# Will this change to a Trainium2 kernel pass its check?

The kernel runs 3 model parts in a row (nomic, lumina, bloom560) on the 8 cores of one Trainium2 chip. It is written with Tile and Bass and kept as a source tree under src/, which a build step joins into one file. The check builds it, runs it in the instruction-level simulator with the race detector on, and compares the outputs with a reference. The source before the change passes.

## The change

~~~diff
--- a/src/bloom/first.py
+++ b/src/bloom/first.py
@@ -2,7 +2,7 @@
 from src.common.names import ADD, MUL, X
 from src.lumina.mod import mod
 def part(k, o, products, ready):
-    return k.dve.do([ready], k.nc.vector.tensor_copy, k.at("b_part0")[:, o, :], products[:, 0, 0:16])
+    return k.dve.do([ready], k.nc.vector.tensor_copy, k.at("b_part0")[:, o : o + 2, :], products[:, :, 0, 0:16])
 def x(k):
     nc, dve = k.nc, k.dve
     flat = k.at("b_part0")[:].rearrange("p b t -> p (b t)")
--- a/src/common/exchange.py
+++ b/src/common/exchange.py
@@ -29,7 +29,7 @@
         self.cc.wait_inc(sem, inc, acquire=[out])
     def send_to_first(self, name, src, store=None):
         (out, sem), n = self._out_and_sem(name), src.shape[0]
-        for arm in self.k.tc.SwitchCoreId([EngineType.Pool, EngineType.SP], n=ARMS):
+        for arm in self.k.tc.SwitchCoreId([EngineType.Pool, EngineType.SP, EngineType.Activation], n=ARMS):
             rank = arm.logical % CORES
             if rank == 0:
                 self.cc.wait_inc(sem, sum(_mask(arm, r).bit_count() for r in range(1, CORES)), acquire=[out])
--- a/src/common/plan.py
+++ b/src/common/plan.py
@@ -2,14 +2,13 @@
 from src.common.arena import SLAB, Buffer, end, pack
 from src.common.names import BF, F32
 from src.lumina import plan as lumina
-from src.lumina.config import PARTS
 from src.nomic import plan as nomic
 SLOTS, KEPT = 28, range(10, 21)
 def whole():
     const = pack(0, ("ident", (128, 128), BF), ("ones", (128, 128), BF), ("rows", (128, 128), BF), ("table", (128, 128), F32), ("eps", (128, 2), F32))
     kept = lumina.persist(end(const))
     folded = lumina.folded(end(kept))
-    over = pack(end(kept), ("l_sum0", (128, 8, 12 * PARTS[0]), BF), ("l_rows0", (PARTS[0], 1536), BF))
+    over = pack(end(kept), ("l_sum0", (128, 8, 384), BF), ("l_rows0", (32, 1536), BF))
     recv1 = pack(end(folded), ("l_zs", (128, 8, 768), BF), ("n_recv", (96, 8, 160), BF))
     recv2 = pack(
         end(folded), ("b_x16s", (128, 8, 128), F32), ("b_px", (128, 8, 128), F32), ("b_every", (128, 8, 16), BF), ("l_mix", (128, 8, 192), BF), ("b_parts", (128, 8, 128), F32),
@@ -23,11 +22,11 @@
     second = lumina.work(heads["qT"].at, end(heads))
     low = bloom.persist(end(second))
     third = {**bloom.work(end(low))}
-    sum1 = pack(end(third), ("l_sum1", (128, 8, 12 * PARTS[1]), BF))
-    h = pack(ring[f"ring{KEPT.stop}"].at, ("l_recv", (128, 8, 192), BF), *((f"l_h2_{q}", (128, 8, 12 * n), BF) for q, n in enumerate(PARTS)))
+    sum1 = pack(end(third), ("l_sum1", (128, 8, 384), BF))
+    h = pack(ring[f"ring{KEPT.stop}"].at, ("l_recv", (128, 8, 192), BF), *((f"l_h2_{q}", (128, 8, 384), BF) for q in range(4)))
     n_w = {"n_w": Buffer(folded["l_w"].at, [128, 3, 6, 192], BF)}
-    rows = {f"l_rows{q}": Buffer(recv2[n].at, [PARTS[q], 1536], BF) for q, n in ((1, "l_mix"), (2, "b_px"), (3, "b_x16s"))}
-    late = {f"l_sum{q}": Buffer(h[f"l_h2_{3 - q}"].at, [128, 8, 12 * PARTS[q]], BF) for q in (2, 3)}
+    rows = {f"l_rows{q}": Buffer(recv2[n].at, [32, 1536], BF) for q, n in ((1, "l_mix"), (2, "b_px"), (3, "b_x16s"))}
+    late = {f"l_sum{q}": Buffer(h[f"l_h2_{q - 2}"].at, [128, 8, 384], BF) for q in (2, 3)}
     assert end(over) <= end(folded) and end(first) <= ring["ring0"].at and end(h) <= SLAB
     assert end(sum1) <= ring[f"ring{KEPT.start}"].at, f"{end(sum1)} past slot {KEPT.start} at {ring[f'ring{KEPT.start}'].at}"
     parts = [const, kept, folded, over, recv1, recv2, heads, first, second, low, third, sum1, ring, h, late, n_w, rows]
--- a/src/lumina/config.py
+++ b/src/lumina/config.py
@@ -17,6 +17,4 @@
 ITEMS = ((0, 0, 2), (0, 2, 5), (0, 5, 8), (1, 0, 4), (1, 4, 8), (2, 0, 4), (2, 4, 6), (2, 6, 8))
 OWN = 128
 EPS = 1e-6
-PARTS = (24, 40, 40, 24)
-STARTS = (0, 24, 64, 104)
 
--- a/src/lumina/ffn.py
+++ b/src/lumina/ffn.py
@@ -1,6 +1,6 @@
 from src.bloom import first
 from src.common.names import ADD, BF, MUL, TANH
-from src.lumina.config import FB, KB, PARTS, STARTS
+from src.lumina.config import FB, KB
 from src.lumina.mod import mod
 def take(k):
     units = {n: [k.stream.take(f"l_{n}", *([None] if n == "down" else [])) for _ in range(3)] for n in ("gate", "up", "down")}
@@ -8,70 +8,70 @@
     k.t["l_gate"], k.t["l_up"] = (lambda b, f, n=n: units[n][b // 4][:, b % 4, f * 128 : f * 128 + 128] for n in ("gate", "up"))
     k.t["l_down"] = lambda b, o: units["down"][o // 4][:, b, o % 4 * 128 : o % 4 * 128 + 128]
 def hidden(k, q, side):
-    nc, pe, act, dve, w = k.nc, k.pe, k.act, k.dve, 8 * PARTS[q]
+    nc, pe, act, dve = k.nc, k.pe, k.act, k.dve
     x, hid = k.at(f"l_h2_{q}")[:].rearrange("p r (b j) -> p b r j", b=KB), k.at(f"l_hid{q % 2}")
-    hid_free = k.t.get(f"l_hid_free{q % 2}")
+    act_free = k.t.get(f"l_hid_free{q % 2}")
     for f in range(FB):
         i = f % 2
         banks, done = (4 + i, 6 + i), []
-        tanh, silu = (k.at(f"l_{n}{i}")[:, 0:w] for n in ("tanh", "silu"))
-        for bank, weights in zip(banks, (k.t["l_gate"], k.t["l_up"])):
-            ps = k.bank(bank)[:, 0:w]
+        tanh, silu = k.at(f"l_tanh{i}"), k.at(f"l_silu{i}")
+        for bank, w in zip(banks, (k.t["l_gate"], k.t["l_up"])):
+            ps = k.bank(bank)[:, 0:256]
             pe.wait(k.free[bank])
             for b in range(KB):
-                inst = nc.tensor.matmul(ps, weights(b, f), x[:, b], start=b == 0, stop=b == KB - 1)
+                inst = nc.tensor.matmul(ps, w(b, f), x[:, b], start=b == 0, stop=b == KB - 1)
             done.append(pe.tick(inst))
             if bank == banks[0]:
-                t = act.do([done[0], k.t.get(f"l_tanh{i}")], nc.scalar.activation, tanh, ps, TANH, scale=0.5)
-                s = k.free[bank] = k.t[f"l_tanh{i}"] = dve.do([t], nc.vector.scalar_tensor_tensor, silu, tanh, 1.0, ps, ADD, MUL)
+                t = act.do([done[0], k.t.get(f"l_tanh{i}")], nc.scalar.activation, tanh[:], ps, TANH, scale=0.5)
+                s = k.free[bank] = k.t[f"l_tanh{i}"] = dve.do([t], nc.vector.scalar_tensor_tensor, silu[:], tanh[:], 1.0, ps, ADD, MUL)
             next(side, None)
         if (q, f) == (3, FB - 1):
             for unit in k.t["l_units"]["gate"] + k.t["l_units"]["up"]:
                 k.stream.release(unit, done[1])
-        k.free[banks[1]] = k.t["l_hid"] = dve.do([s, done[1], hid_free], nc.vector.scalar_tensor_tensor, hid[:, f, 0:w], silu, 0.5, ps, MUL, MUL)
-def product(k, q):
-    n = PARTS[q]
-    return k.at(f"l_part{q % 2}")[:, 0 : 8 * KB * n].rearrange("p (r b j) -> p r b j", r=8, b=KB)
+        k.free[banks[1]] = k.t["l_hid"] = dve.do([s, done[1], act_free], nc.vector.scalar_tensor_tensor, hid[:, f, :], silu[:], 0.5, ps, MUL, MUL)
 def down(k, q, side):
-    nc, pe, act, w = k.nc, k.pe, k.act, 8 * PARTS[q]
-    out, hid = product(k, q), k.at(f"l_hid{q % 2}")
+    nc, pe, act = k.nc, k.pe, k.act
+    part, hid = k.at(f"l_part{q % 2}"), k.at(f"l_hid{q % 2}")
     pe.wait(k.t["l_hid"], *(unit.ready for unit in k.t["l_units"]["down"]))
-    for o in range(KB):
-        bank = 4 + o % 4
+    for o in range(0, KB, 2):
+        bank = 4 + o // 2 % 4
         pe.wait(k.free[bank])
-        for b in range(FB):
-            inst = nc.tensor.matmul(k.bank(bank)[:, 0:w], k.t["l_down"](b, o), hid[:, b, 0:w], start=b == 0, stop=b == FB - 1)
+        for i in range(2):
+            for b in range(FB):
+                inst = nc.tensor.matmul(k.bank(bank)[:, 256 * i : 256 * i + 256], k.t["l_down"](b, o + i), hid[:, b, :], start=b == 0, stop=b == FB - 1)
         done = pe.tick(inst)
-        src = k.bank(bank)[:, 0:w].rearrange("p (r j) -> p r j", r=8)
+        src = k.bank(bank).rearrange("p (o r j) -> p o r j", o=2, r=8)
         taken = first.part(k, o, src, done) if q == 0 and o < 8 else None
-        k.free[bank] = act.do([done, taken], nc.scalar.copy, out[:, :, o, :], src)
+        k.free[bank] = act.do([done, taken], nc.scalar.copy, part[:, :, o : o + 2, :].rearrange("p r o j -> p o r j"), src)
         next(side, None)
     k.t[f"l_hid_free{q % 2}"] = done
 def rows(k, q, pe_bank=None):
-    nc, pe, act, dve, n = k.nc, k.pe, k.act, k.dve, PARTS[q]
-    parts, x = k.at(f"l_sum{q}"), k.at("l_res")[:, :, STARTS[q] : STARTS[q] + n]
-    y, yT = (k.at(f"l_{name}{q % 2}")[:, :, 0:n] for name in ("y", "yT"))
+    nc, pe, act, dve = k.nc, k.pe, k.act, k.dve
+    parts, yT, x = k.at(f"l_sum{q}"), k.at(f"l_yT{q % 2}"), k.at("l_res")[:, :, 32 * q : 32 * q + 32]
     bank = pe_bank or 3
     if pe_bank:
-        total = k.bank(bank)[:, 0 : KB * n]
+        total = k.bank(bank)[:, 0:384]
         pe.wait(k.free[bank])
         for r in range(8):
             inst = nc.tensor.matmul(total, k.ident, parts[:, r, :], start=r == 0, stop=r == 7)
         done = pe.tick(inst)
     else:
-        total = k.at("l_s")[:, 0 : KB * n]
-        for r in range(1, 8):
-            done = dve.do([dve.now], nc.vector.tensor_tensor, total, parts[:, 0, :] if r == 1 else total, parts[:, r, :], ADD)
+        s = k.at("l_s")
+        total = s[:, 0, :]
+        for n in range(4):
+            dve.do([], nc.vector.tensor_tensor, s[:, n, :], parts[:, n, :], parts[:, n + 4, :], ADD)
             yield
-    gate = mod(k, 5).unsqueeze(2).to_broadcast([128, KB, n])
-    free = [k.free[bank], k.t.get(f"l_y{q % 2}")]
-    k.free[bank] = done = dve.do([done, *free], nc.vector.tensor_tensor, y, total.rearrange("p (b j) -> p b j", b=KB), gate, MUL)
+        for n, m in ((0, 2), (1, 3), (0, 1)):
+            done = dve.do([dve.now], nc.vector.tensor_tensor, s[:, n, :], s[:, n, :], s[:, m, :], ADD)
+            yield
+    gate = mod(k, 5).unsqueeze(2).to_broadcast([128, KB, 32])
+    k.free[bank] = done = dve.do([done, k.free[bank], k.t.get(f"l_y{q % 2}")], nc.vector.tensor_tensor, k.at(f"l_y{q % 2}")[:], total.rearrange("p (b j) -> p b j", b=KB), gate, MUL)
     yield
-    ready = k.t[f"l_y{q % 2}"] = dve.do([done, k.t.get(f"l_yT{q % 2}")], nc.vector.tensor_tensor, yT, y, x, ADD)
+    ready = k.t[f"l_y{q % 2}"] = dve.do([done, k.t.get(f"l_yT{q % 2}")], nc.vector.tensor_tensor, yT[:], k.at(f"l_y{q % 2}")[:], x, ADD)
     yield
     for half in range(2):
         yield
-        ps = k.bank(bank, BF)[0:n, 0:768]
+        ps = k.bank(bank, BF)[0:32, 0:768]
         pe.wait(ready, k.free[bank])
         for i in range(6):
             inst = nc.tensor.transpose(ps[:, 128 * i : 128 * i + 128], yT[:, 6 * half + i, :], k.ident)
--- a/src/lumina/oproj.py
+++ b/src/lumina/oproj.py
@@ -3,7 +3,7 @@
 from src.common.names import ADD, BF, MUL
 from src.common.norm import Norm
 from src.common.warm import warm
-from src.lumina.config import EPS, KB, OWN, PARTS, STARTS
+from src.lumina.config import EPS, KB, OWN
 from src.lumina.mod import mod
 def transpose_mix(k):
     nc, pe = k.nc, k.pe
@@ -44,11 +44,11 @@
     norm.center(ready)
     k.act.do([], nc.scalar.copy, k.at("b_x16")[:], x[:, 0:8, 0:16])
     k.t["l_r"] = norm.rstd()
-def part(k, q):
-    nc, dve, n = k.nc, k.dve, PARTS[q]
-    cols, spread = slice(STARTS[q], STARTS[q] + n), lambda ap: ap.unsqueeze(2).to_broadcast([128, KB, n])
+def quarter(k, q):
+    nc, dve = k.nc, k.dve
+    cols, spread = slice(32 * q, 32 * q + 32), lambda ap: ap.unsqueeze(2).to_broadcast([128, KB, 32])
     c = k.at("l_c")[:, :, cols]
-    done = dve.do([k.t["l_r"]], nc.vector.tensor_tensor, c, c, k.at("l_r")[:, cols].unsqueeze(1).to_broadcast([128, KB, n]), MUL)
+    done = dve.do([k.t["l_r"]], nc.vector.tensor_tensor, c, c, k.at("l_r")[:, cols].unsqueeze(1).to_broadcast([128, KB, 32]), MUL)
     done = dve.do([done], nc.vector.tensor_tensor, c, c, spread(k.at("l_scale")[:, 1, :]), MUL)
     dve.do([done], nc.vector.tensor_tensor, k.at(f"l_h{q}")[:], c, spread(mod(k, 3)), ADD)
 
--- a/src/lumina/plan.py
+++ b/src/lumina/plan.py
@@ -1,7 +1,7 @@
 from src.common.arena import end, pack
 from src.common.names import BF, F32
 from src.common.stream import matrix
-from src.lumina.config import KB, KT, OWN, PARTS
+from src.lumina.config import KB, KT, OWN
 def persist(at):
     return pack(
         at, ("l_cond", (128, 2, 12), F32), ("l_c12", (128, 12), BF), ("l_own", (128, 9), F32), ("l_mod", (128, 8, 9), F32), ("l_scale", (128, 2, 12), F32),
@@ -17,17 +17,16 @@
             ("raw", (128, 6, 64), BF), ("ra", (128, 6, 64), BF), ("rb", (128, 6, 64), BF), ("rot", (128, 6, 64), BF),
             ("sqh", (128, 6, 64), BF), ("ss", (128, 6), F32), ("lnh", (128, 6), F32), ("rs", (128, 6), F32))),
     )
-    most = max(PARTS)
     attn = pack(at, ("l_pT0", (128, KT, 512), BF), ("l_pT1", (128, KT, 512), BF), ("b_keys", (128, 16, 2, 4, 64), BF))
     tail = pack(
-        heads, ("l_res", (128, KB, OWN), F32), *((f"l_h{q}", (128, KB, n), BF) for q, n in enumerate(PARTS)), ("l_c", (128, KB, OWN), F32),
-        *((f"l_{n}{i}", (128, 8 * most), F32) for i in range(2) for n in ("tanh", "silu")), *((f"l_hid{i}", (128, 4, 8 * most), BF) for i in range(2)),
+        heads, ("l_res", (128, KB, OWN), F32), *((f"l_h{q}", (128, KB, 32), BF) for q in range(4)), ("l_c", (128, KB, OWN), F32),
+        *((f"l_{n}{i}", (128, 256), F32) for i in range(2) for n in ("tanh", "silu")), *((f"l_hid{i}", (128, 4, 256), BF) for i in range(2)),
     )
     over = {**pack(tail["l_tanh0"].at, ("l_mT", (128, KB, OWN), BF), ("l_sq", (128, KB, OWN), BF)), **pack(tail["l_h0"].at, ("l_xb", (128, KB, OWN), BF))}
     assert tail["l_hid1"].end <= attn["b_keys"].at and tail["l_res"].end <= at
-    down = pack(attn["b_keys"].at, *((f"l_part{i}", (128, 8 * KB * most), BF) for i in range(2)))
-    last = pack(tail["l_c"].at, *((f"l_y{i}", (128, KB, most), F32) for i in range(2)), *((f"l_yT{i}", (128, KB, most), BF) for i in range(2)))
-    sums = pack(tail["l_hid1"].end, ("l_s", (128, KB * most), F32))
+    down = pack(attn["b_keys"].at, *((f"l_part{i}", (128, 8, KB, 32), BF) for i in range(2)))
+    last = pack(tail["l_c"].at, ("l_y0", (128, KB, 32), F32), ("l_y1", (128, KB, 32), F32), ("l_yT0", (128, KB, 32), BF), ("l_yT1", (128, KB, 32), BF))
+    sums = pack(tail["l_hid1"].end, ("l_s", (128, 4, KB * 32), F32))
     return {**front, **attn, **tail, **over, **down, **last, **sums}
 def loads_mod(ins):
     w = ins["lumina_w_mod"]
--- a/src/nomic/qkv.py
+++ b/src/nomic/qkv.py
@@ -2,7 +2,7 @@
 from src.common.names import BF, MUL
 from src.common.rotary import rotate
 from src.nomic.config import HEADS, KB, KT, QT
-AHEAD = 3
+AHEAD = 2
 def transpose_x(k, t):
     nc, pe = k.nc, k.pe
     x, xT = k.at("n_x0" if t < 5 else "n_x1"), k.at("n_xT")
--- a/src/schedule.py
+++ b/src/schedule.py
@@ -15,7 +15,6 @@
 from src.lumina import inputs as l_inputs
 from src.lumina import oproj as l_oproj
 from src.lumina import qkv as l_qkv
-from src.lumina.config import PARTS, STARTS
 from src.nomic import attend, ffn, inputs, oproj, output, qkv
 def nomic(k, ex):
     with section(k, "nomic_qkv"):
@@ -69,7 +68,7 @@
         l_oproj.run(k)
     for q in range(4):
         with section(k, f"lumina_h{q}"):
-            l_oproj.part(k, q)
+            l_oproj.quarter(k, q)
         ex.send(f"h2_{q}", k.at(f"l_h{q}")[:].rearrange("p b j -> p (b j)"))
     ex.send("x16", k.at("b_x16")[:].rearrange("p b t -> p (b t)"))
     with section(k, "bloom_keys"):
@@ -88,30 +87,27 @@
         l_ffn.hidden(k, 0, iter(()))
         l_ffn.down(k, 0, iter(()))
     ex.send("b_part0", k.at("b_part0")[:].rearrange("p b t -> p (b t)"))
-    ex.send("sum0", flat(k, 0))
-    side = after(9, b_attend.steps(k))
+    ex.send("sum0", flat(k.at("l_part0")))
+    side = after(8, b_attend.steps(k))
     with section(k, "lumina_ffn1"):
         l_ffn.hidden(k, 1, side)
         l_ffn.down(k, 1, side)
-    ex.send("sum1", flat(k, 1))
+    ex.send("sum1", flat(k.at("l_part1")))
     ex.next_group()
-    rows = l_ffn.rows(k, 0)
-    with section(k, "lumina_hidden2"):
+    with section(k, "lumina_ffn2"):
+        rows = l_ffn.rows(k, 0)
         l_ffn.hidden(k, 2, both(side, rows))
-        for _ in side:
+        l_ffn.down(k, 2, both(side, rows))
+        for _ in both(side, rows):
             pass
     ex.send("b_mix", k.at("b_mix")[:])
-    with section(k, "lumina_down2"):
-        l_ffn.down(k, 2, rows)
-        for _ in rows:
-            pass
-    ex.send("sum2", flat(k, 2))
+    ex.send("sum2", flat(k.at("l_part0")))
     send_y1(k, ex, 0, [])
     with section(k, "lumina_ffn3"):
-        side = both(l_ffn.rows(k, 1), after(14, b_ffn.steps(k)), after(20, l_ffn.rows(k, 2)))
+        side = both(l_ffn.rows(k, 1), after(12, l_ffn.rows(k, 2)), after(9, b_ffn.steps(k)))
         l_ffn.hidden(k, 3, side)
         l_ffn.down(k, 3, side)
-    ex.send("sum3", flat(k, 3))
+    ex.send("sum3", flat(k.at("l_part1")))
     send_y1(k, ex, 1, [0, 1])
     with section(k, "bloom_parts"):
         for _ in side:
@@ -126,15 +122,18 @@
     with section(k, "bloom_final"):
         final.run(k)
     k.nc.scalar.dma_start(k.outs[2][:, :], k.at("b_y2")[:])
-def flat(k, q):
-    return l_ffn.product(k, q).rearrange("p r b j -> p r (b j)")
-def place(k, q):
-    half, j = divmod(STARTS[q], 64)
-    return k.outs[1][:, :].rearrange("(h r j) c -> h r j c", h=2, r=8)[half, :, j : j + PARTS[q], :]
+def flat(part):
+    return part[:].rearrange("p r b j -> p r (b j)")
+def quarter(k, q):
+    return k.outs[1][:, :].rearrange("(h r j) c -> h r j c", h=2, r=8)[q // 2, :, q % 2 * 32 : q % 2 * 32 + 32, :]
 def send_y1(k, ex, q, stores):
     rows = lambda i: ex.outs[f"y1_{i}"].rearrange("(r j) c -> r j c", r=8)[1:]
-    k.nc.scalar.dma_start(place(k, q)[0], k.at(f"l_rows{q}")[:])
-    ex.send_to_first(f"y1_{q}", k.at(f"l_rows{q}")[:], lambda: [k.nc.sync.dma_start(place(k, i)[1:], rows(i)) for i in stores])
+    k.nc.scalar.dma_start(quarter(k, q)[0], k.at(f"l_rows{q}")[:])
+    def store():
+        for i in stores:
+            for engine, cut in ((k.nc.sync, slice(0, 4)), (k.nc.scalar, slice(4, 7))):
+                engine.dma_start(quarter(k, i)[1:][cut], rows(i)[cut])
+    ex.send_to_first(f"y1_{q}", k.at(f"l_rows{q}")[:], store)
 def store_own_y0(k):
     out, y0 = k.outs[0], k.at("n_y0")
     for h in range(2):
@@ -148,7 +147,7 @@
 def run(tc, ins, outs):
     nc = tc.nc
     base = (nc.sbuf_base + 31) // 32 * 32
-    dram = {name: nc.dram_tensor(name, [n, 1536], BF) for name, n in (("y0_rows", 640), *((f"y1_rows{q}", 8 * n) for q, n in enumerate(PARTS)))}
+    dram = {name: nc.dram_tensor(name, [n, 1536], BF) for name, n in (("y0_rows", 640), *((f"y1_rows{q}", 256) for q in range(4)))}
     with nc.sbuf_tensor("slab", [128, SLAB // 2], BF), tc.manual_schedule():
         k = Core(tc, ins, outs, base, whole())
         k.stream.add(*loads(ins))
~~~

## Review

The change replaces the uneven PARTS by four quarters of 32 and moves sections in src/schedule.py. Which sections and sends does src/schedule.py hold in lines 1 to 80 before the change, and in what order?

~~~text
$ cat -n src/schedule.py | sed -n '1,80p'
1	from src.bloom import attend as b_attend
2	from src.bloom import cache, final, setup
3	from src.bloom import ffn as b_ffn
4	from src.common import consts, heads
5	from src.common.arena import SLAB
6	from src.common.core import Core
7	from src.common.exchange import Exchange
8	from src.common.names import BF
9	from src.common.plan import loads, whole
10	from src.common.section import section
11	from src.common.warm import warm
12	from src.lumina import attend as l_attend
13	from src.lumina import ffn as l_ffn
14	from src.lumina import fold, mod, z
15	from src.lumina import inputs as l_inputs
16	from src.lumina import oproj as l_oproj
17	from src.lumina import qkv as l_qkv
18	from src.lumina.config import PARTS, STARTS
19	from src.nomic import attend, ffn, inputs, oproj, output, qkv
20	def nomic(k, ex):
21	    with section(k, "nomic_qkv"):
22	        inputs.load_weights(k)
23	        inputs.load(k)
24	        k.nc.scalar.preload_act_table_set(k.EXP_LN)
25	        consts.fill(k)
26	        consts.load(k)
27	        heads.fill(k)
28	        k.stream.feed()
29	        warm(k, 7, 14)
30	        qkv.run(k)
31	        consts.table(k, 4)
32	        mod.silu(k)
33	        k.nc.scalar.preload_act_table_set(k.EXP_LN)
34	        fold.fill(k)
35	    with section(k, "nomic_attention"):
36	        attend.run(k)
37	    ex.send("n_mix", k.at("n_send")[:])
38	    with section(k, "modulation"):
39	        mod.product(k, 5)
40	    ex.send("mod", k.at("l_own")[:])
41	    with section(k, "nomic_tail"):
42	        heads.clear_max(k)
43	        warm(k, 7, 8)
44	        oproj.run(k)
45	        ffn.run(k)
46	        k.nc.scalar.preload_act_table_set(k.EXP_LN)
47	        z.run(k)
48	    ex.send("z", k.at("l_z")[:].rearrange("p b c -> p (b c)"))
49	    with section(k, "nomic_rows"):
50	        l_inputs.load(k)
51	        fold.bias(k, 6)
52	        l_inputs.tables(k)
53	        output.run(k)
54	        warm(k, 7, 22)
55	    store_own_y0(k)
56	def lumina(k, ex):
57	    with section(k, "lumina_qkv"):
58	        l_qkv.run(k)
59	    ex.send_to_first("y0", k.at("n_y0")[:].rearrange("p h c -> p (h c)"), lambda: store_y0(k, ex))
60	    ex.next_group()
61	    with section(k, "lumina_attention"):
62	        setup.load(k)
63	        setup.constants(k)
64	        cache.load(k)
65	        l_attend.run(k)
66	    ex.send("l_mix", k.at("l_mix")[:])
67	    with section(k, "lumina_oproj"):
68	        setup.run(k, 1)
69	        l_oproj.run(k)
70	    for q in range(4):
71	        with section(k, f"lumina_h{q}"):
72	            l_oproj.part(k, q)
73	        ex.send(f"h2_{q}", k.at(f"l_h{q}")[:].rearrange("p b j -> p (b j)"))
74	    ex.send("x16", k.at("b_x16")[:].rearrange("p b t -> p (b t)"))
75	    with section(k, "bloom_keys"):
76	        cache.keys(k, range(8, 16), 2, act_only=True)
77	        warm(k, 4, 20)
78	def after(n, side):
79	    for _ in range(n):
80	        yield
~~~

Lines 1 to 80 showed the sections up to bloom_keys and the sends of h2_0 to h2_3. What do the remaining lines do with the side iterators, the sends of sum0 to sum3, and send_y1 before the change?

~~~text
$ cat -n src/schedule.py | sed -n '78,157p'
78	def after(n, side):
79	    for _ in range(n):
80	        yield
81	    yield from side
82	def both(*sides):
83	    while [side for side in sides if next(side, side) is not side]:
84	        yield
85	def lumina_ffn_and_bloom(k, ex):
86	    with section(k, "lumina_ffn0"):
87	        l_ffn.take(k)
88	        l_ffn.hidden(k, 0, iter(()))
89	        l_ffn.down(k, 0, iter(()))
90	    ex.send("b_part0", k.at("b_part0")[:].rearrange("p b t -> p (b t)"))
91	    ex.send("sum0", flat(k, 0))
92	    side = after(9, b_attend.steps(k))
93	    with section(k, "lumina_ffn1"):
94	        l_ffn.hidden(k, 1, side)
95	        l_ffn.down(k, 1, side)
96	    ex.send("sum1", flat(k, 1))
97	    ex.next_group()
98	    rows = l_ffn.rows(k, 0)
99	    with section(k, "lumina_hidden2"):
100	        l_ffn.hidden(k, 2, both(side, rows))
101	        for _ in side:
102	            pass
103	    ex.send("b_mix", k.at("b_mix")[:])
104	    with section(k, "lumina_down2"):
105	        l_ffn.down(k, 2, rows)
106	        for _ in rows:
107	            pass
108	    ex.send("sum2", flat(k, 2))
109	    send_y1(k, ex, 0, [])
110	    with section(k, "lumina_ffn3"):
111	        side = both(l_ffn.rows(k, 1), after(14, b_ffn.steps(k)), after(20, l_ffn.rows(k, 2)))
112	        l_ffn.hidden(k, 3, side)
113	        l_ffn.down(k, 3, side)
114	    ex.send("sum3", flat(k, 3))
115	    send_y1(k, ex, 1, [0, 1])
116	    with section(k, "bloom_parts"):
117	        for _ in side:
118	            pass
119	    ex.send("b_parts", k.at("b_part")[:])
120	    send_y1(k, ex, 2, [2])
121	    with section(k, "lumina_rows3"):
122	        warm(k, 4, 8)
123	        for _ in l_ffn.rows(k, 3, 3):
124	            pass
125	    send_y1(k, ex, 3, [3])
126	    with section(k, "bloom_final"):
127	        final.run(k)
128	    k.nc.scalar.dma_start(k.outs[2][:, :], k.at("b_y2")[:])
129	def flat(k, q):
130	    return l_ffn.product(k, q).rearrange("p r b j -> p r (b j)")
131	def place(k, q):
132	    half, j = divmod(STARTS[q], 64)
133	    return k.outs[1][:, :].rearrange("(h r j) c -> h r j c", h=2, r=8)[half, :, j : j + PARTS[q], :]
134	def send_y1(k, ex, q, stores):
135	    rows = lambda i: ex.outs[f"y1_{i}"].rearrange("(r j) c -> r j c", r=8)[1:]
136	    k.nc.scalar.dma_start(place(k, q)[0], k.at(f"l_rows{q}")[:])
137	    ex.send_to_first(f"y1_{q}", k.at(f"l_rows{q}")[:], lambda: [k.nc.sync.dma_start(place(k, i)[1:], rows(i)) for i in stores])
138	def store_own_y0(k):
139	    out, y0 = k.outs[0], k.at("n_y0")
140	    for h in range(2):
141	        k.nc.scalar.dma_start(out[256 + 512 * h : 320 + 512 * h, :], y0[0:64, h, :])
142	        k.nc.scalar.dma_start(out[128 * h : 128 * h + 16, :], y0[64:80, h, :])
143	def store_y0(k, ex):
144	    rows, out = ex.outs["y0"].rearrange("(r j) (h c) -> r j h c", r=8, h=2), k.outs[0]
145	    for h in range(2):
146	        k.nc.sync.dma_start(out[320 + 512 * h : 768 + 512 * h, :].rearrange("(r j) c -> r j c", r=7), rows[1:, 0:64, h, :])
147	        k.nc.sync.dma_start(out[128 * h + 16 : 128 * h + 128, :].rearrange("(r j) c -> r j c", r=7), rows[1:, 64:80, h, :])
148	def run(tc, ins, outs):
149	    nc = tc.nc
150	    base = (nc.sbuf_base + 31) // 32 * 32
151	    dram = {name: nc.dram_tensor(name, [n, 1536], BF) for name, n in (("y0_rows", 640), *((f"y1_rows{q}", 8 * n) for q, n in enumerate(PARTS)))}
152	    with nc.sbuf_tensor("slab", [128, SLAB // 2], BF), tc.manual_schedule():
153	        k = Core(tc, ins, outs, base, whole())
154	        k.stream.add(*loads(ins))
155	        ex = Exchange(k, dram)
156	        ex.next_group()
157	        nomic(k, ex)
~~~

The same lines 1 to 80 named Exchange, imported from src.common.exchange, whose switch the change widens to the Activation engine. How do send, send_to_first and next_group place their waits and buffers?

~~~text
$ cat -n src/common/exchange.py | sed -n '1,80p'
1	from contextlib import ExitStack
2	from concourse.libnrt import PhysicalAddress, get_dma_mask_from_physical, logical_to_physical_core_id
3	from concourse.mybir import EngineType
4	CORES = 8
5	ARMS = 256
6	ALL = [list(range(CORES))]
7	GATHER, SCATTER = ("R p c -> S p R c", "repeat"), ("R p s f -> s p R f", "rearrange")
8	FIRST = ("to core 0", None)
9	GROUPS = (
10	    {"mod": ("l_mod", GATHER), "n_mix": ("n_recv", SCATTER), "z": ("l_zs", GATHER), "y0": ("y0_rows", FIRST)},
11	    {"l_mix": ("l_recv", SCATTER), "x16": ("b_x16s", GATHER), **{f"h2_{q}": (f"l_h2_{q}", GATHER) for q in range(4)},
12	     "b_part0": ("b_px", GATHER), "sum0": ("l_sum0", SCATTER), "sum1": ("l_sum1", SCATTER)},
13	    {"b_mix": ("b_every", GATHER), "b_parts": ("b_parts", GATHER), "sum2": ("l_sum2", SCATTER), "sum3": ("l_sum3", SCATTER),
14	     **{f"y1_{q}": (f"y1_rows{q}", FIRST) for q in range(4)}},
15	)
16	class Exchange:
17	    def __init__(self, k, dram):
18	        self.k, self.dram, self.stack, self.group = k, dram, ExitStack(), -1
19	    def next_group(self):
20	        self.stack.close()
21	        self.group += 1
22	        self.transfers = GROUPS[self.group]
23	        self.outs = {name: self.dram[buf][:, :] if buf in self.dram else self.k.at(buf)[:] for name, (buf, _) in self.transfers.items()}
24	        self.cc = self.stack.enter_context(self.k.tc.collective(replica_groups=ALL, shared_outs=list(self.outs.values()), sems=len(self.outs)))
25	    def send(self, name, src):
26	        pattern, form = self.transfers[name][1]
27	        out, sem = self._out_and_sem(name)
28	        inc = self.cc.remote_dma_broadcast_einops(out, src, remote_sem=sem, **{form: pattern})
29	        self.cc.wait_inc(sem, inc, acquire=[out])
30	    def send_to_first(self, name, src, store=None):
31	        (out, sem), n = self._out_and_sem(name), src.shape[0]
32	        for arm in self.k.tc.SwitchCoreId([EngineType.Pool, EngineType.SP], n=ARMS):
33	            rank = arm.logical % CORES
34	            if rank == 0:
35	                self.cc.wait_inc(sem, sum(_mask(arm, r).bit_count() for r in range(1, CORES)), acquire=[out])
36	                if store:
37	                    store()
38	            else:
39	                to = _address(arm, 0)
40	                self.cc.remote_dma(out[n * rank : n * rank + n, :], src, remote_sem=sem, pid=to.pnc, routing_id=to.rid, dma_engine_mask=_mask(arm, rank))
41	    def _out_and_sem(self, name):
42	        return self.outs[name], self.cc.sems[list(self.transfers).index(name)]
43	    def close(self):
44	        self.stack.close()
45	def _physical(arm, rank):
46	    return logical_to_physical_core_id(arm.logical - arm.logical % CORES + rank, int(arm) // 128)
47	def _address(arm, rank):
48	    return PhysicalAddress.from_phys(_physical(arm, rank))
49	def _mask(arm, rank):
50	    return get_dma_mask_from_physical(_physical(arm, rank), _physical(arm, 0))
~~~

src/schedule.py lines 110 to 115 showed l_rows1 sent after down of part 3 with side only partly drained; src/common/exchange.py lines 32 to 40 showed the switch on Pool and SP alone. Hazards to close: l_rows1 sent before rows(1) ends; Activation DMAs that lost a wait; l_sum2, l_sum3 and l_s placement; dve overwrites of l_y and bank 3. How many yields does rows hold?

~~~text
$ cat -n src/lumina/ffn.py | sed -n '1,80p'
1	from src.bloom import first
2	from src.common.names import ADD, BF, MUL, TANH
3	from src.lumina.config import FB, KB, PARTS, STARTS
4	from src.lumina.mod import mod
5	def take(k):
6	    units = {n: [k.stream.take(f"l_{n}", *([None] if n == "down" else [])) for _ in range(3)] for n in ("gate", "up", "down")}
7	    k.t["l_units"] = units
8	    k.t["l_gate"], k.t["l_up"] = (lambda b, f, n=n: units[n][b // 4][:, b % 4, f * 128 : f * 128 + 128] for n in ("gate", "up"))
9	    k.t["l_down"] = lambda b, o: units["down"][o // 4][:, b, o % 4 * 128 : o % 4 * 128 + 128]
10	def hidden(k, q, side):
11	    nc, pe, act, dve, w = k.nc, k.pe, k.act, k.dve, 8 * PARTS[q]
12	    x, hid = k.at(f"l_h2_{q}")[:].rearrange("p r (b j) -> p b r j", b=KB), k.at(f"l_hid{q % 2}")
13	    hid_free = k.t.get(f"l_hid_free{q % 2}")
14	    for f in range(FB):
15	        i = f % 2
16	        banks, done = (4 + i, 6 + i), []
17	        tanh, silu = (k.at(f"l_{n}{i}")[:, 0:w] for n in ("tanh", "silu"))
18	        for bank, weights in zip(banks, (k.t["l_gate"], k.t["l_up"])):
19	            ps = k.bank(bank)[:, 0:w]
20	            pe.wait(k.free[bank])
21	            for b in range(KB):
22	                inst = nc.tensor.matmul(ps, weights(b, f), x[:, b], start=b == 0, stop=b == KB - 1)
23	            done.append(pe.tick(inst))
24	            if bank == banks[0]:
25	                t = act.do([done[0], k.t.get(f"l_tanh{i}")], nc.scalar.activation, tanh, ps, TANH, scale=0.5)
26	                s = k.free[bank] = k.t[f"l_tanh{i}"] = dve.do([t], nc.vector.scalar_tensor_tensor, silu, tanh, 1.0, ps, ADD, MUL)
27	            next(side, None)
28	        if (q, f) == (3, FB - 1):
29	            for unit in k.t["l_units"]["gate"] + k.t["l_units"]["up"]:
30	                k.stream.release(unit, done[1])
31	        k.free[banks[1]] = k.t["l_hid"] = dve.do([s, done[1], hid_free], nc.vector.scalar_tensor_tensor, hid[:, f, 0:w], silu, 0.5, ps, MUL, MUL)
32	def product(k, q):
33	    n = PARTS[q]
34	    return k.at(f"l_part{q % 2}")[:, 0 : 8 * KB * n].rearrange("p (r b j) -> p r b j", r=8, b=KB)
35	def down(k, q, side):
36	    nc, pe, act, w = k.nc, k.pe, k.act, 8 * PARTS[q]
37	    out, hid = product(k, q), k.at(f"l_hid{q % 2}")
38	    pe.wait(k.t["l_hid"], *(unit.ready for unit in k.t["l_units"]["down"]))
39	    for o in range(KB):
40	        bank = 4 + o % 4
41	        pe.wait(k.free[bank])
42	        for b in range(FB):
43	            inst = nc.tensor.matmul(k.bank(bank)[:, 0:w], k.t["l_down"](b, o), hid[:, b, 0:w], start=b == 0, stop=b == FB - 1)
44	        done = pe.tick(inst)
45	        src = k.bank(bank)[:, 0:w].rearrange("p (r j) -> p r j", r=8)
46	        taken = first.part(k, o, src, done) if q == 0 and o < 8 else None
47	        k.free[bank] = act.do([done, taken], nc.scalar.copy, out[:, :, o, :], src)
48	        next(side, None)
49	    k.t[f"l_hid_free{q % 2}"] = done
50	def rows(k, q, pe_bank=None):
51	    nc, pe, act, dve, n = k.nc, k.pe, k.act, k.dve, PARTS[q]
52	    parts, x = k.at(f"l_sum{q}"), k.at("l_res")[:, :, STARTS[q] : STARTS[q] + n]
53	    y, yT = (k.at(f"l_{name}{q % 2}")[:, :, 0:n] for name in ("y", "yT"))
54	    bank = pe_bank or 3
55	    if pe_bank:
56	        total = k.bank(bank)[:, 0 : KB * n]
57	        pe.wait(k.free[bank])
58	        for r in range(8):
59	            inst = nc.tensor.matmul(total, k.ident, parts[:, r, :], start=r == 0, stop=r == 7)
60	        done = pe.tick(inst)
61	    else:
62	        total = k.at("l_s")[:, 0 : KB * n]
63	        for r in range(1, 8):
64	            done = dve.do([dve.now], nc.vector.tensor_tensor, total, parts[:, 0, :] if r == 1 else total, parts[:, r, :], ADD)
65	            yield
66	    gate = mod(k, 5).unsqueeze(2).to_broadcast([128, KB, n])
67	    free = [k.free[bank], k.t.get(f"l_y{q % 2}")]
68	    k.free[bank] = done = dve.do([done, *free], nc.vector.tensor_tensor, y, total.rearrange("p (b j) -> p b j", b=KB), gate, MUL)
69	    yield
70	    ready = k.t[f"l_y{q % 2}"] = dve.do([done, k.t.get(f"l_yT{q % 2}")], nc.vector.tensor_tensor, yT, y, x, ADD)
71	    yield
72	    for half in range(2):
73	        yield
74	        ps = k.bank(bank, BF)[0:n, 0:768]
75	        pe.wait(ready, k.free[bank])
76	        for i in range(6):
77	            inst = nc.tensor.transpose(ps[:, 128 * i : 128 * i + 128], yT[:, 6 * half + i, :], k.ident)
78	        lane, copy = (act, nc.scalar.copy) if half else (dve, nc.vector.tensor_copy)
79	        k.t[f"l_yT{q % 2}"] = pe.tick(inst)
80	        ready = k.free[bank] = lane.do([k.t[f"l_yT{q % 2}"]], copy, k.at(f"l_rows{q}")[:, 768 * half : 768 * half + 768], ps)
~~~

The change replaces PARTS sizes in src/common/plan.py and swaps the homes of l_sum2 and l_sum3. Which buffers, ends and assertions does the whole plan hold before the change?

~~~text
$ cat -n src/common/plan.py | sed -n '1,60p'
1	from src.bloom import plan as bloom
2	from src.common.arena import SLAB, Buffer, end, pack
3	from src.common.names import BF, F32
4	from src.lumina import plan as lumina
5	from src.lumina.config import PARTS
6	from src.nomic import plan as nomic
7	SLOTS, KEPT = 28, range(10, 21)
8	def whole():
9	    const = pack(0, ("ident", (128, 128), BF), ("ones", (128, 128), BF), ("rows", (128, 128), BF), ("table", (128, 128), F32), ("eps", (128, 2), F32))
10	    kept = lumina.persist(end(const))
11	    folded = lumina.folded(end(kept))
12	    over = pack(end(kept), ("l_sum0", (128, 8, 12 * PARTS[0]), BF), ("l_rows0", (PARTS[0], 1536), BF))
13	    recv1 = pack(end(folded), ("l_zs", (128, 8, 768), BF), ("n_recv", (96, 8, 160), BF))
14	    recv2 = pack(
15	        end(folded), ("b_x16s", (128, 8, 128), F32), ("b_px", (128, 8, 128), F32), ("b_every", (128, 8, 16), BF), ("l_mix", (128, 8, 192), BF), ("b_parts", (128, 8, 128), F32),
16	    )
17	    heads = pack(
18	        max(end(recv1), end(recv2)), ("qT", (128, 3, 1024), BF), ("kT", (128, 3, 1280), BF), ("v", (128, 10, 3, 65), BF),
19	        *((f"{n}{i}", s, t) for i in range(2) for n, s, t in (("part", (128, 4, 3), F32), ("negm", (128, 4), BF), ("recip", (128, 4), F32))),
20	    )
21	    ring = pack(SLAB - SLOTS * 4096, *((f"ring{i}", (128, 2048), BF) for i in range(SLOTS)))
22	    first = nomic.work(end(heads))
23	    second = lumina.work(heads["qT"].at, end(heads))
24	    low = bloom.persist(end(second))
25	    third = {**bloom.work(end(low))}
26	    sum1 = pack(end(third), ("l_sum1", (128, 8, 12 * PARTS[1]), BF))
27	    h = pack(ring[f"ring{KEPT.stop}"].at, ("l_recv", (128, 8, 192), BF), *((f"l_h2_{q}", (128, 8, 12 * n), BF) for q, n in enumerate(PARTS)))
28	    n_w = {"n_w": Buffer(folded["l_w"].at, [128, 3, 6, 192], BF)}
29	    rows = {f"l_rows{q}": Buffer(recv2[n].at, [PARTS[q], 1536], BF) for q, n in ((1, "l_mix"), (2, "b_px"), (3, "b_x16s"))}
30	    late = {f"l_sum{q}": Buffer(h[f"l_h2_{3 - q}"].at, [128, 8, 12 * PARTS[q]], BF) for q in (2, 3)}
31	    assert end(over) <= end(folded) and end(first) <= ring["ring0"].at and end(h) <= SLAB
32	    assert end(sum1) <= ring[f"ring{KEPT.start}"].at, f"{end(sum1)} past slot {KEPT.start} at {ring[f'ring{KEPT.start}'].at}"
33	    parts = [const, kept, folded, over, recv1, recv2, heads, first, second, low, third, sum1, ring, h, late, n_w, rows]
34	    out = {name: b for part in parts for name, b in part.items()}
35	    assert sum(map(len, parts)) == len(out), "two buffers of one name"
36	    return out
37	def loads(ins):
38	    n_o, n_ffn = nomic.loads(ins)
39	    l_qkv, l_o, l_ffn = lumina.loads(ins)
40	    return lumina.loads_mod(ins) + n_o + n_ffn[:18] + l_qkv + n_ffn[18:], l_o + l_ffn + bloom.loads(ins)
~~~

src/common/plan.py places folded after lumina tables that were not printed yet. Which sizes do l_part, l_hid, l_y, l_yT and l_s have in src/lumina/plan.py, and what lies beside them?

~~~text
$ cat -n src/lumina/plan.py | sed -n '1,60p'
1	from src.common.arena import end, pack
2	from src.common.names import BF, F32
3	from src.common.stream import matrix
4	from src.lumina.config import KB, KT, OWN, PARTS
5	def persist(at):
6	    return pack(
7	        at, ("l_cond", (128, 2, 12), F32), ("l_c12", (128, 12), BF), ("l_own", (128, 9), F32), ("l_mod", (128, 8, 9), F32), ("l_scale", (128, 2, 12), F32),
8	        ("l_shift", (128, 12), BF), ("l_xT", (128, 6, OWN), BF), ("l_ln", (128, OWN), F32), ("l_r", (128, OWN), F32),
9	    )
10	def folded(at):
11	    return pack(at, ("l_w", (128, 6, 576), BF), ("l_wt", (128, 576), F32), ("l_bias", (128, 576), BF), ("l_ones", (128, 128), BF))
12	def work(heads, at):
13	    front = pack(
14	        at, ("l_c6", (128, 6, OWN), F32), ("l_sq6", (128, 6, OWN), BF), ("l_z", (128, 6, OWN), BF),
15	        ("l_cos", (128, KT, 32), BF), ("l_sin", (128, KT, 32), BF), ("l_gain", (128, 2, 64), BF), ("l_tabs", (128, 2, 2, KT, 64), BF),
16	        *((f"l_{n}{i}", s, t) for i in range(2) for n, s, t in (
17	            ("raw", (128, 6, 64), BF), ("ra", (128, 6, 64), BF), ("rb", (128, 6, 64), BF), ("rot", (128, 6, 64), BF),
18	            ("sqh", (128, 6, 64), BF), ("ss", (128, 6), F32), ("lnh", (128, 6), F32), ("rs", (128, 6), F32))),
19	    )
20	    most = max(PARTS)
21	    attn = pack(at, ("l_pT0", (128, KT, 512), BF), ("l_pT1", (128, KT, 512), BF), ("b_keys", (128, 16, 2, 4, 64), BF))
22	    tail = pack(
23	        heads, ("l_res", (128, KB, OWN), F32), *((f"l_h{q}", (128, KB, n), BF) for q, n in enumerate(PARTS)), ("l_c", (128, KB, OWN), F32),
24	        *((f"l_{n}{i}", (128, 8 * most), F32) for i in range(2) for n in ("tanh", "silu")), *((f"l_hid{i}", (128, 4, 8 * most), BF) for i in range(2)),
25	    )
26	    over = {**pack(tail["l_tanh0"].at, ("l_mT", (128, KB, OWN), BF), ("l_sq", (128, KB, OWN), BF)), **pack(tail["l_h0"].at, ("l_xb", (128, KB, OWN), BF))}
27	    assert tail["l_hid1"].end <= attn["b_keys"].at and tail["l_res"].end <= at
28	    down = pack(attn["b_keys"].at, *((f"l_part{i}", (128, 8 * KB * most), BF) for i in range(2)))
29	    last = pack(tail["l_c"].at, *((f"l_y{i}", (128, KB, most), F32) for i in range(2)), *((f"l_yT{i}", (128, KB, most), BF) for i in range(2)))
30	    sums = pack(tail["l_hid1"].end, ("l_s", (128, KB * most), F32))
31	    return {**front, **attn, **tail, **over, **down, **last, **sums}
32	def loads_mod(ins):
33	    w = ins["lumina_w_mod"]
34	    return [("l_wmod", (128, 4, 384), [(0, w[u * 512 : u * 512 + 512, c * 384 : c * 384 + 384])]) for c in range(3) for u in range(3)]
35	def loads(ins):
36	    qkv = []
37	    for u in range(4):
38	        rows = slice(u * 384, u * 384 + 384)
39	        qkv.append(("l_qkv", (128, 3, 576), [(192 * i, ins[f"lumina_w_{n}"][rows, :]) for i, n in enumerate("kqv")]))
40	    ffn = [unit for n in ("gate", "up", "down") for unit in matrix(f"l_{n}", ins[f"lumina_w_{n}"], 4, 512)]
41	    return qkv, matrix("l_o", ins["lumina_w_o"], 4, 512), ffn
~~~

rows(1) needs 12 advances against 8 from hidden and 6 from down in the new code. The change starts b_ffn steps at the tenth advance: which banks and tiles do those steps use?

~~~text
$ grep -rnE . src/bloom/ffn.py
1:from src.bloom.config import KB
2:from src.bloom.norm import norm
3:from src.common.linear import Weights, project
4:from src.common.names import ADD, BF, MUL, TANH
5:def product(k, name, units, bank, rhs, nk, nb, ready):
6:    ps = k.bank(bank)[:, 0 : nb * 16].rearrange("p (b t) -> p b t", b=nb)
7:    k.pe.wait(k.free[bank], *ready)
8:    per = nb // units
9:    for u in range(units):
10:        w = Weights(k, name, 1, nk, per * 128)
11:        w.take()
12:        for i in range(per):
13:            inst = project(k, ps[:, u * per + i, :], w, i * 128, rhs, nk)
14:            if nk * (i + 1) == 16 and i + 1 < per:
15:                yield
16:        done = k.pe.tick(inst)
17:        w.release(done)
18:        if u + 1 < units:
19:            yield
20:    k.t[name] = ps, done
21:def oproj(k):
22:    nc, dve = k.nc, k.dve
23:    yield from product(k, "b_o", 4, 0, lambda i: k.at("b_every")[:, i, :], 8, KB, [])
24:    (y, done), x1 = k.t["b_o"], k.at("b_x1")
25:    k.free[0] = done = dve.do([done], nc.vector.tensor_tensor, x1[:], y, k.at("b_x")[:], ADD)
26:    done = dve.do([done], nc.vector.tensor_tensor, x1[:], x1[:], k.vec("bloom560_b_o").unsqueeze(2).to_broadcast([128, KB, 16]), ADD)
27:    cast = k.act.do([done], nc.scalar.copy, k.at("b_xb")[:], x1[:])
28:    yield
29:    yield
30:    yield from norm(k, x1, k.at("b_xb"), cast, "g_m", "b_m")
31:def hidden(k):
32:    nc, dve, act = k.nc, k.dve, k.act
33:    yield from product(k, "b_up", 2, 1, lambda i: k.at("b_hT")[:, i, :], 8, 4, [k.t["b_hT"]])
34:    u, done = k.t["b_up"]
35:    pre, cube, t = (k.at(n)[:] for n in ("b_pre", "b_cube", "b_tanh"))
36:    k.free[1] = done = dve.do([done], nc.vector.tensor_tensor, pre, u, k.vec("bloom560_b_up").unsqueeze(2).to_broadcast([128, 4, 16]), ADD)
37:    done = dve.do([done], nc.vector.tensor_tensor, cube, pre, pre, MUL)
38:    done = dve.do([done], nc.vector.tensor_scalar, cube, cube, 0.044715, 1.0, MUL, ADD)
39:    done = dve.do([done], nc.vector.tensor_tensor, cube, cube, pre, MUL)
40:    done = act.do([done], nc.scalar.activation, t, cube, TANH, scale=0.7978845608028654)
(52 lines in all)
~~~

The b_attend steps also shift against rows(0). Which banks and tiles do the first steps of src/bloom/attend.py use?

~~~text
$ grep -rnE . src/bloom/attend.py
1:from src.bloom import first
2:from src.bloom.norm import norm
3:from src.common.names import ADD, BF, EXP, MAX, MUL, X
4:def project(k):
5:    nc, pe, dve, act, hT = k.nc, k.pe, k.dve, k.act, k.t["b_hT"]
6:    wide = dve.do([hT], nc.vector.tensor_copy, k.at("b_hT2")[:], k.at("b_hT")[:].unsqueeze(3).to_broadcast([128, 8, 16, 2]))
7:    qk, wv = k.stream.take("b_qk"), k.stream.take("b_v")
8:    acc = k.bank(0)[:, 0:32].rearrange("p (n t) -> p n t", n=2)
9:    pe.wait(hT, k.free[0])
10:    for n in range(2):
11:        for b in range(8):
12:            inst = nc.tensor.matmul(acc[:, n, :], qk[:, b, n * 128 : n * 128 + 128], k.at("b_hT")[:, b, :], start=b == 0, stop=b == 7)
13:    done = pe.tick(inst)
14:    k.stream.release(qk, done)
15:    q = acc[:, 0, :]
16:    for h in range(2):
17:        rows = slice(64 * h, 64 * h + 64)
18:        dve.do([done, k.t["b_zero"]], nc.vector.tensor_scalar, k.at("b_qbd")[rows, h::34], q[rows, :], k.vec("bloom560_b_q")[rows, :], None, ADD)
19:    k.t["b_q"] = k.free[0] = dve.do([], nc.vector.tensor_scalar, k.at("b_kn")[:], acc[:, 1, :], k.vec("bloom560_b_k"), None, ADD)
20:    yield
21:    acc = k.bank(1)[0:32, 0:128]
22:    pe.do([k.free[1], k.t["b_small"], wide], nc.tensor.matmul, acc, k.ones[0:1, 0:32], k.at("b_bv")[:], start=True, stop=False)
23:    for b in range(8):
24:        inst = nc.tensor.matmul(acc, k.at("b_hT2")[:, b, :, :].rearrange("p t h -> p (t h)"), wv[:, b, :], start=False, stop=b == 7)
25:    done = pe.tick(inst)
26:    k.stream.release(wv, done)
27:    k.t["b_vn"] = k.free[1] = act.do([done], nc.scalar.copy, k.at("b_vn")[:], acc)
28:    yield
29:def softmax(k):
30:    nc, pe, dve, act = k.nc, k.pe, k.dve, k.act
31:    s, sn = k.bank(2)[0:32, :], k.bank(1)[0:32, 0:1]
32:    pe.wait(k.t["b_q"], k.free[2], k.free[1])
33:    for b in range(16):
34:        lhsT = k.at("b_qbd")[:, 32 * b : 32 * b + 32]
35:        nc.tensor.matmul(s, lhsT, k.at("b_kT")[:, b, :, :], start=b == 0, stop=b == 15)
36:        inst = nc.tensor.matmul(sn, lhsT, k.at("b_kn")[:, b : b + 1], start=b == 0, stop=b == 15)
37:        if b in (5, 10):
38:            yield
39:    done = pe.tick(inst)
40:    sc, pn = k.at("b_sc"), k.at("b_pn")
(78 lines in all)
~~~

Lines 1 to 40 of src/bloom/ffn.py showed banks 0 and 1 in oproj and hidden. Which banks and tiles do the last lines use, and which steps write b_part?

~~~text
$ cat -n src/bloom/ffn.py | sed -n '38,52p'
38	    done = dve.do([done], nc.vector.tensor_scalar, cube, cube, 0.044715, 1.0, MUL, ADD)
39	    done = dve.do([done], nc.vector.tensor_tensor, cube, cube, pre, MUL)
40	    done = act.do([done], nc.scalar.activation, t, cube, TANH, scale=0.7978845608028654)
41	    done = dve.do([done], nc.vector.scalar_tensor_tensor, t, t, 1.0, pre, ADD, MUL)
42	    k.t["b_hid"] = dve.do([done], nc.vector.tensor_scalar, k.at("b_hid")[:], t, 0.5, None, MUL)
43	    yield
44	    yield
45	def down(k):
46	    yield from product(k, "b_down", 2, 0, lambda i: k.at("b_hid")[:, i, :], 4, KB, [k.t["b_hid"]])
47	    y, done = k.t["b_down"]
48	    k.free[0] = k.dve.do([done], k.nc.vector.tensor_copy, k.at("b_part")[:].rearrange("p (b t) -> p b t", b=KB), y)
49	def steps(k):
50	    yield from oproj(k)
51	    yield from hidden(k)
52	    yield from down(k)
~~~

The banks printed of src/bloom lie at 0 to 2 and those of rows at 3, so the lines printed show no bank shared with those steps. src/common/exchange.py line 32 calls SwitchCoreId with an engine list that the change widens by Activation. Which lines of lib/concourse/tile.py define the switch and wait_inc?

~~~text
$ grep -rnE 'def SwitchCoreId|switch_core_id|SwitchCoreId|def tile_critical|def wait_inc' lib/concourse/tile.py
(library or docs, not printed)
~~~

The grep of lib/concourse/tile.py pointed to wait_inc at line 727 with a remark on arms at line 756. How does wait_inc order later readers on other engines, such as a store on Activation in the same arm?

~~~text
$ cat -n lib/concourse/tile.py | sed -n '726,800p'
(library or docs, not printed)
~~~

The docstring at lib/concourse/tile.py lines 737 to 782 says of buffers that the peers wrote and that acquire= names: whatever this core reads from them or writes to them afterwards waits until the announced data has arrived. The size of l_s grows to 6144 bytes behind l_hid1, and l_part0 starts behind KT times 2048 bytes. What are KT, KB and FB in src/lumina/config.py?

~~~text
$ grep -rnE . src/lumina/config.py
1:ALL8 = ("core_a", "core_b", "hbm")
2:SHARDS = {
3:    "lumina_w_mod": (None, ALL8),
4:    "lumina_b_mod": (ALL8,),
5:    "lumina_w_q": (None, ALL8),
6:    "lumina_w_k": (None, ALL8),
7:    "lumina_w_v": (None, ALL8),
8:    "lumina_w_gate": (None, ALL8),
9:    "lumina_w_up": (None, ALL8),
10:    "lumina_w_down": (ALL8,),
11:}
12:T, D, FF = 1024, 1536, 4096
13:KB = D // 128
14:FB = 4
15:HEADS = 3
16:QT = KT = 8
17:ITEMS = ((0, 0, 2), (0, 2, 5), (0, 5, 8), (1, 0, 4), (1, 4, 8), (2, 0, 4), (2, 4, 6), (2, 6, 8))
18:OWN = 128
19:EPS = 1e-6
20:PARTS = (24, 40, 40, 24)
21:STARTS = (0, 24, 64, 104)
~~~

KT is 8, KB 12 and FB 4 (src/lumina/config.py lines 13 to 16), which closes the l_s question: from the qT start, l_s ends at 6144+3072+6144+4096+4096+6144 = 29696, while qT and kT alone put b_keys past 6144+7680+8*1024*2 = 30208. Not read: how Activation fares in the switch. Does the changed kernel pass the check?

## Verdict

1. The change makes four quarters of 32, pairs down outputs per bank, enlarges l_s, merges two sections, shifts the side steps and adds Activation to the switch.
2. Memory: l_s ends at 29696 and l_part0 starts past 30208. l_sum0 plus l_rows0 take 6144+3072 = 9216 bytes, inside folded (plan.py lines 12 and 31). l_sum2 and l_sum3 swap between l_h2_0 and l_h2_1, 6144 bytes each.
3. Unfinished l_rows1 weighs most. rows(1) needs 4+3+1+1+2 = 11 yields, so 12 advances; hidden gives 4*2 = 8 and down 12/2 = 6, so 14. It ends before send_y1 1. rows(2) gets two adds there; bloom_parts drains the rest.
4. Banks: rows uses 3, the bloom products and softmax 0 to 2, hidden and down 4 to 7. The paired groups in a bank run one after the other.
5. l_s reuse: the yT op waits for the op that read l_s (ffn.py lines 68 and 70).
6. Activation stores read buffers that the peers wrote and that wait_inc names in acquire=; this core's later reads of them wait for the arrivals (tile.py lines 739 to 741); the peers' y1 sends precede the blocked work. Likely safe.
7. Open, low weight: Activation table loads around the switch.

Forecast: passes.

## The check

~~~text
tile_stack_nomic_lumina_bloom560.py: 45 modules, 1597 lines
Relative error of output 0 in the simulator: 3.199e-03
Relative error of output 1 in the simulator: 3.839e-03
Relative error of output 2 in the simulator: 5.302e-03
1 passed
~~~

## What the pass rests on

The check passed, which settles that the changed kernel passes but not why. The choice on which it rests most is likely that rows(1) finishes inside lumina_ffn3: 12 advances needed, 14 given by 8 in hidden and 6 in down. Does a delay of three advances, which leaves its second half for bloom_parts, make the kernel fail?

The order guarded is that both halves of l_rows1 are written inside lumina_ffn3 before send_y1 1 reads them. With rows(1) delayed by three, its second half falls on advance 12+3 = 15 of 14, so bloom_parts writes columns 768 to 1535 after the send. Those bytes were last written through l_mix, which src/common/plan.py line 29 puts on the same place, so the store of l_rows1 should read bytes of another tensor.

~~~diff
--- a/src/schedule.py
+++ b/src/schedule.py
@@ -104,7 +104,7 @@
     ex.send("sum2", flat(k.at("l_part0")))
     send_y1(k, ex, 0, [])
     with section(k, "lumina_ffn3"):
-        side = both(l_ffn.rows(k, 1), after(12, l_ffn.rows(k, 2)), after(9, b_ffn.steps(k)))
+        side = both(after(3, l_ffn.rows(k, 1)), after(12, l_ffn.rows(k, 2)), after(9, b_ffn.steps(k)))
         l_ffn.hidden(k, 3, side)
         l_ffn.down(k, 3, side)
     ex.send("sum3", flat(k.at("l_part1")))
~~~

Bad read: the build should succeed, and the simulator should stop at a read of l_rows1 whose second half was last written through l_mix, likely with a message of "potentially conflicting with".

~~~text
tile_stack_nomic_lumina_bloom560.py: 45 modules, 1597 lines
E   concourse.bass_interp.WorkerFailure: Worker process crashed during simulation: 1 (exit code 1), 4 (exit code 1), 6 (exit code 1), 7 (exit code 1), 8 (exit code 1)
E   Worker 1 raised RuntimeError: Attempt to read data for sbuf tensor timed_kernel/l_rows1_6194 (id: 191) accessed memory that's potentially conflicting with
E     - timed_kernel/l_mix_3417 (debug: Some(OpDebugInfo(OpDebugInfoData { op_name: None, tensorizer_id: None, filename: Some("tile_stack_nomic_lumina_bloom560.py"), lineno: Some(39), bass_funcname: Some("common_arena__Arena.at"), kernel_name: Some("test_tile_stack_nomic_lumina_bloom560:timed_kernel"), 
E    [len(self.mem_ids) = 201]
E   caused by RuntimeError: in instruction I-6205: OpDebugInfo(OpDebugInfoData { op_name: None, tensorizer_id: None, filename: Some("tile_stack_nomic_lumina_bloom560.py"), lineno: Some(1560), bass_funcname: Some("schedule__send_y1"), kernel_name: Some("test_tile_stack_nomic_lumina_bloom560:timed_kernel"), 
E   (The other workers' errors are in this exception's `raised`, and on stderr.)
1 failed
~~~

## Why

In src/lumina/ffn.py, rows(1) fills l_rows1 in steps that hidden and down of part 3 advance; src/schedule.py then sends sum3 and calls send_y1, which stores and sends l_rows1. In the changed kernel rows(1) needs 12 advances and gets 8 from hidden and 6 from down, so both halves are issued before send_y1. With rows(1) delayed by three it needed 15, and the run failed in send_y1: a read of l_rows1 conflicted with l_mix, which src/common/plan.py puts at the same place. The message does not say which half. The runs do not isolate the other edits, such as the larger l_s, the Activation engine in the switch, or AHEAD. In these runs send_y1 of l_rows1 held where rows(1) finished within the advances ahead of it (12 of 20 before the change, 12 of 14 after), and failed where it did not.

Read before the verdict: src/schedule.py:1-80, src/schedule.py:78-157, src/common/exchange.py:1-80, src/lumina/ffn.py:1-80, src/common/plan.py:1-60, src/lumina/plan.py:1-60, src/bloom/ffn.py:38-52, lib/concourse/tile.py:726-800.
